# Will this change to a Trainium2 kernel pass its check?

The kernel runs 3 model parts in a row (aimv2, helium, llama1b) on the 8 cores of one Trainium2 chip. It is written with Tile and Bass and kept as a source tree under src/, which a build step joins into one file. The check builds it, runs it in the instruction-level simulator with the race detector on, and compares the outputs with a reference. The source before the change passes.

## The change

~~~diff
--- a/src/order.py
+++ b/src/order.py
@@ -9,11 +9,11 @@
     ("a.query_key", 1, 3, "act"), ("a.query_key", 0, 2, "act"),
     ("a.scores", 1), ("a.values", 0, "act"), ("a.scores", 2), ("a.values", 1, "dve"), ("a.query_key", 0, 3, "dve"), ("a.values", 2, "act"), ("a.norm", 1), ("a.values", 3, "dve"), ("a.turn_p", 1, "dve"),
     ("a.scores", 3), ("a.norm", 2), ("a.mix", 1), ("a.turn_p", 2, "act"), ("a.norm", 3), ("a.mix", 2), ("a.turn_p", 3, "dve"), ("g.turn",), ("a.mix", 3), ("a.gains", "a.w_g", 0), ("a.scores", 0), ("a.gains", "a.w_g", 1),
-    ("a.project", 1), ("a.gains", "a.w_u", 0), ("a.project", 2), ("a.gains", "a.w_u", 1), ("a.project", 3), ("load", 3), ("a.norm", 0), ("a.turn_p", 0, "act"), ("a.mix", 0), ("load", 6), ("h.diagonals",), ("consts.more", "select"), ("consts.more", "swap"), ("consts.more", "causal"),
-    ("a.squares_x1", 1), ("a.gate", 1), ("a.root_x1", 1), ("a.up", 1), ("a.activate", 1), ("a.squares_x1", 2), ("a.gate", 2), ("a.finish", 1), ("a.turn_hid", 1), ("a.root_x1", 2), ("a.down", 1), ("load", 3), ("a.up", 2), ("a.activate", 2), ("a.squares_x1", 3), ("a.gate", 3), ("a.finish", 2), ("a.turn_hid", 2), ("a.root_x1", 3), ("a.down", 2), ("core",), ("load", 2), ("a.fold", 1), ("a.project", 0), ("load", 1), ("a.up", 3), ("a.activate", 3),
-    ("h.fold", 0, "act"), ("h.fold", 1, "act"), ("a.finish", 3), ("h.fold", 2, "dve"), ("a.turn_hid", 3), ("h.fold", 3, "act"), ("a.down", 3), ("load", 1), ("h.fold", 4, "act"), ("h.first.tables",), ("h.fold", 5, "dve"), ("h.fold", 6, "act"), ("a.fold", 2), ("load", 2), ("h.fold", 7, "dve"),
-    ("h.squares", 0), ("h.first.query_key",), ("h.first.values",), ("h.root", 0), ("h.first.swap",), ("a.squares_x1", 0), ("a.gate", 0), ("h.first.scale",), ("h.first.rotate",), ("h.first.attend",), ("a.root_x1", 0), ("h.first.mix",), ("load", 2), ("h.multiply", 0), ("h.scale", 0), ("a.activate", 0), ("h.rotate", 0), ("a.fold", 3), ("load", 2), ("h.squares", 1), ("h.multiply", 1), ("h.turn", 0), ("h.root", 1), ("h.scale", 1), ("h.rotate", 1), ("h.scores", 0, 0), ("h.scores", 0, 1), ("h.first.collect",), ("load", 4), ("a.up", 0), ("h.turn", 1), ("h.norm", 0, 0), ("h.norm", 0, 1), ("h.turn_p", 0, 0, "act"), ("h.turn_p", 0, 1, "dve"), ("h.scores", 1, 0), ("h.scores", 1, 1), ("a.finish", 0), ("h.mix", 0), ("h.send_mix", 0), ("load", 4), ("h.squares", 2), ("h.multiply", 2), ("h.root", 2), ("a.turn_hid", 0),
+    ("a.project", 1), ("a.gains", "a.w_u", 0), ("warm", 2, 6), ("a.project", 2), ("a.gains", "a.w_u", 1), ("warm", 2, 6), ("a.project", 3), ("load", 9), ("warm", 3, 6), ("h.diagonals",), ("consts.more", "select"), ("consts.more", "swap"), ("consts.more", "causal"),
+    ("a.squares_x1", 1), ("a.gate", 1), ("a.up", 1), ("a.root_x1", 1), ("a.activate", 1), ("a.squares_x1", 2), ("a.gate", 2), ("a.finish", 1), ("a.turn_hid", 1), ("a.root_x1", 2), ("a.down", 1), ("load", 3), ("a.norm", 0), ("a.up", 2), ("a.turn_p", 0, "act"), ("a.activate", 2), ("a.squares_x1", 3), ("a.mix", 0), ("a.gate", 3), ("a.finish", 2), ("a.turn_hid", 2), ("a.root_x1", 3), ("core",), ("a.fold", 1), ("load", 4), ("a.down", 2), ("a.up", 3), ("a.activate", 3),
+    ("h.fold", 0, "act"), ("h.fold", 1, "act"), ("a.finish", 3), ("h.fold", 2, "dve"), ("a.turn_hid", 3), ("h.fold", 3, "act"), ("h.fold", 4, "act"), ("a.down", 3), ("h.first.tables",), ("h.fold", 5, "dve"), ("h.fold", 6, "act"), ("h.fold", 7, "dve"), ("a.fold", 2), ("load", 3),
+    ("h.squares", 0), ("h.first.query_key",), ("h.first.values",), ("h.root", 0), ("h.first.swap",), ("a.project", 0), ("h.first.scale",), ("h.first.rotate",), ("h.first.attend",), ("h.first.mix",), ("h.multiply", 0), ("h.scale", 0), ("h.rotate", 0), ("a.fold", 3), ("load", 3), ("h.squares", 1), ("h.multiply", 1), ("h.first.collect",), ("h.turn", 0), ("h.root", 1), ("h.scale", 1), ("h.scores", 0, 0), ("h.scores", 0, 1), ("h.rotate", 1), ("a.squares_x1", 0), ("a.gate", 0), ("a.root_x1", 0), ("h.norm", 0, 0), ("h.norm", 0, 1), ("h.turn", 1), ("h.turn_p", 0, 0, "act"), ("h.turn_p", 0, 1, "dve"), ("a.activate", 0), ("h.scores", 1, 0), ("h.scores", 1, 1), ("h.mix", 0), ("h.send_mix", 0), ("load", 6), ("a.up", 0), ("h.squares", 2),
     ("consts.more", "turn64"), ("consts.more", "lower"), ("consts.more", "upper"), ("l.clear",), ("consts.more", "pick"),
-    ("l.gather",), ("h.scale", 2), ("l.turn_keys", 0, "act"), ("h.norm", 1, 0), ("h.norm", 1, 1), ("l.root",), ("l.multiply",), ("h.turn_p", 1, 0, "act"), ("h.turn_p", 1, 1, "act"), ("a.down", 0), ("l.scale",), ("h.rotate", 2), ("h.mix", 1), ("h.send_mix", 1), ("load", 4), ("l.rotate",), ("l.turn_keys", 1, "dve"), ("h.turn", 2), ("l.spread",), ("l.turn_keys", 2, "act"), ("l.turn_keys", 3, "dve"), ("h.scores", 2, 0), ("h.scores", 2, 1), ("l.turn_keys", 4, "act"), ("l.turn_keys", 5, "dve"), ("h.norm", 2, 0), ("h.norm", 2, 1), ("l.turn_keys", 6, "act"), ("l.turn_keys", 7, "dve"), ("h.turn_p", 2, 0, "act"), ("h.turn_p", 2, 1, "act"), ("l.score",), ("h.mix", 2), ("h.send_mix", 2), ("l.softmax",), ("h.project", 0), ("h.send", 0), ("l.turn",), ("l.own",), ("l.mix",), ("l.project",), ("a.fold", 0), ("h.project", 1), ("h.send", 1), ("a.rows", 1, "act"), ("a.rows", 2, "act"), ("h.project", 2), ("h.send", 2), ("a.rows", 3, "act"), ("h.write", 0), ("l.add_up",), ("h.write", 1), ("a.rows", 0, "dve"), ("h.write", 2),
+    ("l.gather",), ("a.finish", 0), ("h.norm", 1, 0), ("h.norm", 1, 1), ("l.root",), ("l.multiply",), ("a.turn_hid", 0), ("h.turn_p", 1, 0, "act"), ("h.turn_p", 1, 1, "act"), ("l.scale",), ("h.multiply", 2), ("h.root", 2), ("l.rotate",), ("h.scale", 2), ("h.mix", 1), ("h.send_mix", 1), ("load", 6), ("l.turn_keys", 0, "act"), ("l.spread",), ("h.rotate", 2), ("a.down", 0), ("l.turn_keys", 1, "dve"), ("l.turn_keys", 2, "act"), ("h.turn", 2), ("l.turn_keys", 3, "dve"), ("l.turn_keys", 4, "act"), ("h.scores", 2, 0), ("h.scores", 2, 1), ("l.turn_keys", 5, "dve"), ("l.turn_keys", 6, "act"), ("l.turn_keys", 7, "dve"), ("l.score",), ("h.norm", 2, 0), ("h.norm", 2, 1), ("l.softmax",), ("h.turn_p", 2, 0, "act"), ("h.turn_p", 2, 1, "act"), ("h.project", 0), ("h.send", 0), ("l.turn",), ("l.own",), ("l.mix",), ("h.mix", 2), ("h.send_mix", 2), ("l.project",), ("a.fold", 0), ("h.project", 1), ("h.send", 1), ("a.rows", 1, "act"), ("a.rows", 2, "act"), ("h.project", 2), ("h.send", 2), ("a.rows", 3, "act"), ("h.write", 0), ("l.add_up",), ("h.write", 1), ("a.rows", 0, "dve"), ("h.write", 2),
 ]
 
~~~

## Review

The change reorders entries of the schedule in src/order.py, adds entries named warm, and changes the counts of the load entries. This call asks which files src/ holds.

~~~text
$ wc -l src/*
    1 src/NAME
   26 src/aimv2/attend.py
   18 src/aimv2/config.py
   56 src/aimv2/ffn.py
   11 src/aimv2/fold.py
   24 src/aimv2/loads.py
   23 src/aimv2/norm_in.py
   14 src/aimv2/outproj.py
   11 src/aimv2/output.py
   45 src/aimv2/plan.py
   19 src/aimv2/qkv.py
  206 src/build.py
   19 src/chunks.py
   77 src/common/arena.py
   36 src/common/columns.py
   51 src/common/consts.py
   13 src/common/dims.py
   56 src/common/exchange.py
   17 src/common/kit.py
    4 src/common/matmul.py
   28 src/common/norm.py
    9 src/common/order.py
   38 src/common/pipeline.py
   10 src/common/rope.py
    9 src/common/softmax.py
   21 src/common/stream.py
   12 src/common/transpose.py
    8 src/common/warm.py
   30 src/helium/attend.py
   17 src/helium/config.py
   72 src/helium/first.py
   21 src/helium/fold.py
   17 src/helium/loads.py
   19 src/helium/outproj.py
   51 src/helium/plan.py
   31 src/helium/qkv.py
   12 src/llama1b/cache.py
   18 src/llama1b/config.py
   17 src/llama1b/loads.py
   26 src/llama1b/mix.py
   28 src/llama1b/outproj.py
   44 src/llama1b/plan.py
   42 src/llama1b/qkv.py
   45 src/llama1b/scores.py
   25 src/main.py
   18 src/order.py
   17 src/received.py
    7 src/schedule.py
  111 src/steps.py
 1530 total
~~~

The listing gave src/common/arena.py as 77 lines. This call asks how memory is placed and what guards its reuse.

~~~text
$ cat -n src/common/arena.py | sed -n '1,77p'
1	from typing import NamedTuple
2	from src.common.dims import BANK, P, PSUM, SIZE
3	LIMIT = 190 * 1024
4	START, END = "start", "end"
5	class Buffer(NamedTuple):
6	    name: str
7	    shape: tuple
8	    dtype: object
9	    born: str
10	    dies: str
11	    count: int = 1
12	    rows: int = P
13	    shared: bool = False
14	    @property
15	    def bytes(self):
16	        n = SIZE[self.dtype]
17	        for d in self.shape:
18	            n *= d
19	        return -(-n // 32) * 32
20	    def life(self, index, order):
21	        def places(steps):
22	            if steps in (START, END):
23	                return [-1 if steps == START else len(order)]
24	            if steps.startswith("load:"):
25	                return loading(*map(int, steps.split(":")[1:]), order)
26	            every = self.count == 1 or self.shared
27	            mine = [i for i, s in enumerate(order) if s[0] in steps.split() and (every or s[1] == index)]
28	            assert mine, f"{self.name}: no step {steps} {index}"
29	            return mine
30	        return min(places(self.born)), max(places(self.dies))
31	def loading(first, end, order):
32	    places, done = [], 0
33	    for i, step in enumerate(order):
34	        if step[0] == "load":
35	            if done < end and done + step[1] > first:
36	                places.append(i)
37	            done += step[1]
38	    return places
39	def lay_out(buffers, order):
40	    placed, offsets = [], {}
41	    todo = [(b, i, *b.life(i, order)) for b in buffers for i in range(b.count)]
42	    todo.sort(key=lambda x: (x[2] - x[3], -x[0].bytes))
43	    for b, i, lo, hi in todo:
44	        assert lo <= hi, (b.name, i)
45	        start = 0
46	        for s, e in sorted((s, e) for s, e, l, h in placed if l <= hi and lo <= h):
47	            if start + b.bytes <= s:
48	                break
49	            start = max(start, e)
50	        placed.append((start, start + b.bytes, lo, hi))
51	        offsets[b.name, i] = start
52	    return offsets, max(e for _, e, _, _ in placed)
53	class Arena:
54	    def __init__(self, tc, stack, buffers, order):
55	        names = [b.name for b in buffers]
56	        assert len(set(names)) == len(names), "two buffers share a name"
57	        self.buffers = {b.name: b for b in buffers}
58	        self.offsets, top = lay_out(buffers, order)
59	        assert top <= LIMIT, f"the plan needs {top} bytes of SBUF"
60	        self.sbuf = stack.enter_context(tc.tile_pool(name="arena", bufs=1))
61	        self.psum = stack.enter_context(tc.tile_pool(name="banks", bufs=1, space=PSUM))
62	        self.tiles, self.turn = {}, {}
63	    def __call__(self, name, index=0):
64	        if (name, index) not in self.tiles:
65	            b = self.buffers[name]
66	            assert index < b.count, (name, index)
67	            label = name.replace(".", "_") + f"_{index}"
68	            self.tiles[name, index] = self.sbuf.tile([b.rows, *b.shape], b.dtype, name=label, offset=self.offsets[name, index])
69	        return self.tiles[name, index]
70	    def all_of(self, name):
71	        return [self(name, i) for i in range(self.buffers[name].count)]
72	    def tile_of(self, view):
73	        return next(t for t in self.tiles.values() if t[:].tensor.name == view.tensor.name)
74	    def bank(self, ring, shape, dtype):
75	        turn = self.turn[ring] = self.turn.get(ring, -1) + 1
76	        index = ring[turn % len(ring)]
77	        return self.psum.tile(list(shape), dtype, name=f"bank{index}", offset=index * BANK)
~~~

src/common/arena.py places each SBUF buffer from the places of its born and dies steps in the order, asserts lo <= hi and top <= LIMIT, and hands out PSUM banks in rings by turn. This call asks which buffers the first layer declares, with which born and dies steps.

~~~text
$ cat -n src/aimv2/plan.py | sed -n '1,45p'
1	from src.aimv2.config import HC, KD, KH, T, TILES
2	from src.chunks import loads
3	from src.common.arena import END, START, Buffer
4	from src.common.dims import BF16, CORES, F32, P
5	RECEIVED = [
6	    Buffer("a.mix_all", (KD, P), BF16, START, "a.project", TILES),
7	    Buffer("a.x1_all", (KD, P), BF16, START, "a.gate a.up", TILES),
8	    Buffer("a.part_all", (CORES, P), BF16, START, "a.fold", TILES),
9	    Buffer("a.y_all", (KD, P), BF16, START, END, TILES),
10	]
11	BUFFERS = RECEIVED + [
12	    Buffer("a.x", (KD * P,), BF16, START, "a.scale", TILES),
13	    Buffer("a.xr", (TILES, P), BF16, START, "a.project"),
14	    Buffer("a.stats", (2,), F32, "a.squares", "a.scale", TILES),
15	    Buffer("a.xn", (KD * P,), BF16, "a.squares", "a.turn", TILES),
16	    Buffer("a.hT", (KD, P), BF16, "a.turn", "a.query_key a.values", TILES, shared=True),
17	    Buffer("a.w_qkv", (KD, P), BF16, START, "a.query_key a.values", 3, shared=True),
18	    Buffer("a.w_o", (KD, P), BF16, START, "a.project"),
19	    Buffer("a.w_g", (KD // 2, HC), BF16, loads("a.hidden"), "a.gate", 2, shared=True),
20	    Buffer("a.w_u", (KD // 2, HC), BF16, loads("a.hidden"), "a.up", 2, shared=True),
21	    Buffer("a.w_d", (KD * P,), BF16, loads("a.hidden"), "a.down", KH, shared=True),
22	    Buffer("a.qT", (T,), BF16, "a.query_key", "a.scores"),
23	    Buffer("a.kT", (T,), BF16, "a.query_key", "a.scores"),
24	    Buffer("a.v", (TILES, P), BF16, "a.values", "a.mix"),
25	    Buffer("a.soft", (4,), F32, "a.scores", "a.norm", TILES),
26	    Buffer("a.p", (T,), BF16, "a.scores", "a.turn_p", TILES),
27	    Buffer("a.pT", (TILES, P), BF16, "a.turn_p", "a.mix", TILES),
28	    Buffer("a.mix", (P,), BF16, "a.mix", END, TILES),
29	    Buffer("a.x1", (P,), F32, "a.project", "a.fold", TILES),
30	    Buffer("a.x1_msg", (P,), BF16, "a.project", END, TILES),
31	    Buffer("a.sq", (KD, P), BF16, "a.squares_x1", "a.root_x1", TILES),
32	    Buffer("a.rms", (3,), F32, "a.root_x1", "a.finish", TILES),
33	    Buffer("a.tanh", (HC,), F32, "a.activate", "a.activate", TILES),
34	    Buffer("a.gate", (HC,), F32, "a.activate", "a.finish", TILES),
35	    Buffer("a.hid", (HC,), BF16, "a.finish", "a.turn_hid", TILES),
36	    Buffer("a.hidT", (KH, P), BF16, "a.turn_hid", "a.down", TILES),
37	    Buffer("a.part", (CORES, P), BF16, "a.down", END, TILES),
38	    Buffer("a.y_msg", (P,), BF16, "a.fold", END, TILES),
39	    Buffer("a.y_rows", (KD * P,), BF16, "a.rows", END, TILES),
40	]
41	IN, QK, V = (0, 1, 2, 5), (3, 4, 6, 7), (0, 1)
42	SCORE, PT, MIX = (2, 5), (6, 7), (3, 4)
43	OUT, SUMS = (0,), (2,)
44	GATE, UP, HIDT, DOWN = (3, 5), (4,), (0,), (0, 1)
45	FOLD, ROWS = (2,), (0, 1)
~~~

The listing gave src/common/order.py as 9 lines. This call asks what it does.

~~~text
$ cat -n src/common/order.py | sed -n '1,9p'
1	from concourse import mybir
2	E = mybir.EngineType
3	ALL = {E.PE, E.Activation, E.DVE, E.Pool, E.SP}
4	def in_written_order(tc):
5	    return tc.manual_schedule(engines=ALL)
6	def wait_for(tc, section, earlier):
7	    why = mybir.DependencyInfo(mybir.DependencyClass.Sync, mybir.DependencyReason.DATA)
8	    name = earlier.name if hasattr(earlier, "name") else earlier.ins.name
9	    tc.add_manual_dep(section, name, why, reason="queue policy")
~~~

MIX holds banks 3 and 4 and UP holds bank 4; the new order puts a.mix 0 between a.activate 2 and a.finish 2. This call asks which step reads the a.up bank last.

~~~text
$ cat -n src/aimv2/ffn.py | sed -n '1,56p'
1	from functools import partial
2	from src.aimv2.config import D, EPS, HC, KD, KH, ROOT, rows_of
3	from src.aimv2.plan import DOWN, GATE, HIDT, SUMS, UP
4	from src.common.dims import ACT, ALU, BF16, F32, P, cols
5	from src.common.exchange import SCATTER
6	from src.common.matmul import accumulate
7	from src.common.pipeline import Job
8	from src.common.norm import root_of_slots, squares_of_slots
9	from src.common.transpose import copy_out
10	def gains(kit, name, half):
11	    w, g, n = kit.arena(name, half), kit.arena("g.aimv2_g_m")[:, 0, :], KD // 2
12	    for k in range(n):
13	        kit.nc.vector.tensor_scalar(w[:, k, :], w[:, k, :], g[:, half * n + k : half * n + k + 1], None, ALU.mult)
14	def squares(kit, t):
15	    squares_of_slots(kit, kit.arena("a.sq", t), kit.arena("a.x1_all", t))
16	def root(kit, t):
17	    root_of_slots(kit, kit.arena("a.rms", t)[:, 0:1], kit.arena("a.sq", t)[:], SUMS, D, EPS)
18	def multiply(kit, t, weight, ring):
19	    arena = kit.arena
20	    x, n, bank = arena("a.x1_all", t), KD // 2, arena.bank(ring, [P, HC], F32)
21	    accumulate(kit, bank[:], [(x[:, k, :], arena(weight, k // n)[:, k % n, :]) for k in range(KD)])
22	    return bank
23	def gate(kit, t):
24	    kit.notes["gate", t] = multiply(kit, t, "a.w_g", GATE)
25	def up(kit, t):
26	    kit.notes["up", t] = multiply(kit, t, "a.w_u", UP)
27	def activate(kit, t):
28	    arena, nc, rms = kit.arena, kit.nc, kit.arena("a.rms", t)
29	    half, square, g = rms[:, 1:2], rms[:, 2:3], kit.notes["gate", t]
30	    nc.vector.tensor_scalar(half, rms[:, 0:1], ROOT / 2, None, ALU.mult)
31	    nc.vector.tensor_scalar(square, half, half, 2.0, ALU.mult, ALU.mult)
32	    tanh, lin = arena("a.tanh", t), arena("a.gate", t)
33	    nc.scalar.activation(tanh[:], g[:], ACT.Tanh, scale=half)
34	    nc.vector.scalar_tensor_tensor(lin[:], tanh[:], 1.0, g[:], ALU.add, ALU.mult)
35	def finish(kit, t):
36	    square, u = kit.arena("a.rms", t)[:, 2:3], kit.notes["up", t]
37	    kit.nc.vector.scalar_tensor_tensor(kit.arena("a.hid", t)[:], kit.arena("a.gate", t)[:], square, u[:], ALU.mult, ALU.mult)
38	def turn_hid(kit, t):
39	    hid, hidT = kit.arena("a.hid", t), kit.arena("a.hidT", t)
40	    bank = kit.arena.bank(HIDT, [P, KH, P], BF16)
41	    for f in range(KH):
42	        n = rows_of(f)
43	        kit.nc.tensor.transpose(bank[:n, f, :], hid[:, f * P : f * P + n], kit.const.eye[:])
44	    full = HC // P
45	    copy_out(kit, hidT[:, :full, :], bank[:, :full, :], "dve")
46	    copy_out(kit, hidT[: rows_of(full), full, :], bank[: rows_of(full), full, :], "act")
47	def down(kit, t):
48	    arena, jobs = kit.arena, []
49	    hidT, part = arena("a.hidT", t), arena("a.part", t)
50	    for half, engine in enumerate(("dve", "act")):
51	        bank, out = arena.bank(DOWN, [P, D // 2], F32), part[:, half * 4 : half * 4 + 4, :]
52	        pairs = [(hidT[: rows_of(f), f, :], arena("a.w_d", f)[: rows_of(f), cols(half, D // 2)]) for f in range(KH)]
53	        full = bank[:].rearrange("p (r c) -> p r c", c=P)
54	        jobs.append(Job(bank, bank[:], pairs).to(engine, partial(copy_out, kit, out, full, engine), part))
55	    kit.last_message = kit.pipelines.run("down", jobs)
56	    kit.exchange.send(arena("a.part_all", t)[:], part[:], SCATTER)
~~~

The plan gives SCORE banks 2 and 5, PT banks 6 and 7, and the new order moves a.norm 0 past a.gate 2. This call asks whether a.norm still reads the score bank.

~~~text
$ cat -n src/aimv2/attend.py | sed -n '1,26p'
1	from src.aimv2.config import T, TILES
2	from src.aimv2.plan import MIX, PT, SCORE
3	from src.common.dims import BF16, F32, P, cols
4	from src.common.exchange import SPREAD
5	from src.common.matmul import accumulate
6	from src.common.softmax import exponents, normalise
7	from src.common.transpose import copy_out, flip
8	def scores(kit, t):
9	    arena = kit.arena
10	    bank = arena.bank(SCORE, [P, T], F32)
11	    accumulate(kit, bank[:], [(arena("a.qT")[:, cols(t)], arena("a.kT")[:])])
12	    exponents(kit, arena("a.p", t)[:], bank[:], arena("a.soft", t))
13	def norm(kit, t):
14	    normalise(kit, kit.arena("a.p", t)[:], kit.arena("a.soft", t))
15	def turn_p(kit, t, engine):
16	    p = kit.arena("a.p", t)
17	    bank = kit.arena.bank(PT, [P, TILES, P], BF16)
18	    flip(kit, bank, [p[:, cols(j)] for j in range(TILES)])
19	    copy_out(kit, kit.arena("a.pT", t)[:], bank[:], engine)
20	def mix(kit, t):
21	    arena = kit.arena
22	    pT, v, out = arena("a.pT", t), arena("a.v"), arena("a.mix", t)
23	    bank = arena.bank(MIX, [P, P], F32)
24	    accumulate(kit, bank[:], [(v[:, j, :], pT[:, j, :]) for j in range(TILES)])
25	    kit.last_message = copy_out(kit, out[:], bank[:], "act")
26	    kit.exchange.send(arena("a.mix_all", t)[:], out[:], SPREAD)
~~~

a.norm holds no bank; a.activate reads the gate bank and a.finish the up bank. Hazards now: (A) a.mix 0 between a.up 2 and a.finish 2 on bank 4; (B) h.turn 1 between a.gate 0 and a.activate 0. This call asks which banks and engines h.turn uses.

~~~text
$ cat -n src/helium/qkv.py | sed -n '1,31p'
1	from src.common.dims import ACT, ALU, BF16, F32, P
2	from src.common.matmul import accumulate
3	from src.common.norm import root_of_slots, squares_of_slots
4	from src.common.rope import rotate
5	from src.common.transpose import copy_out, flip, scaled_copy
6	from src.helium.config import E, EPS, HEADS, KD, QKV, ROOT, SCALE, Y, source
7	from src.helium.plan import QKV_RING, SUMS, TURN
8	def squares(kit, i):
9	    squares_of_slots(kit, kit.arena("h.sq", i), kit.arena("a.y_all", source(i)))
10	def root(kit, i):
11	    rms = kit.arena("h.rms", i)
12	    root_of_slots(kit, rms[:, 0:1], kit.arena("h.sq", i)[:], SUMS, Y, EPS)
13	    kit.nc.gpsimd.tensor_scalar(rms[:, 1:2], rms[:, 0:1], ROOT, None, ALU.mult)
14	def multiply(kit, i):
15	    y, w = kit.arena("a.y_all", source(i)), kit.arena("h.w")
16	    bank = kit.notes["qkv", i] = kit.arena.bank(QKV_RING, [P, QKV], F32)
17	    return accumulate(kit, bank[:], [(y[:, k, :], w[:, k, :]) for k in range(KD)])
18	def scale(kit, i):
19	    kit.nc.scalar.activation(kit.arena("h.qkv", i)[:], kit.notes["qkv", i][:], ACT.Copy, scale=kit.arena("h.rms", i)[:, 1:2])
20	def rotate_heads(kit, i):
21	    arena, n = kit.arena, HEADS + 1
22	    qkv, prod, qk = arena("h.qkv", i), arena("h.prod", i), arena("h.qk", i)
23	    halves = lambda ap: [ap.rearrange("p (h two e) -> p h two e", h=n, two=2)[:, :, c] for c in range(2)]
24	    cos, sin = (arena("h.angles")[:, c, i : i + 1, :].to_broadcast([P, n, E // 2]) for c in range(2))
25	    rotate(kit, halves(qk[:].rearrange("p h e -> p (h e)")), halves(qkv[:, : n * E]), cos, sin, [prod[:, c] for c in range(4)])
26	def turn(kit, i):
27	    arena, n = kit.arena, HEADS + 1
28	    qk, out = arena("h.qk", i), arena.bank(TURN, [P, n, P], BF16)
29	    flip(kit, out, [qk[:, h, :] for h in range(n)])
30	    scaled_copy(kit, arena("h.qT", i)[:], out[:, :HEADS, :], SCALE, "act")
31	    copy_out(kit, arena("h.kT")[:, i, :], out[:, HEADS, :], "dve")
~~~

Hazards A and B turn on what a tile slot waits for when a later reader of the old tile stands behind the new tile. This call asks where the documentation speaks of release and of deadlock.

~~~text
$ grep -rnE '[Dd]eadlock|released|release of|manual_schedule' docs
(library or docs, not printed)
~~~

The grep pointed to docs/trainium-docs/programming-models/02-tile.md lines 184 to 206: inside a manual schedule region the written order holds on each engine that the region lists, and the compile stops with a deadlock where an instruction needs a pool slot and only an instruction written after it on its own engine frees that slot. This call asks for every ring with bank 5 in it.

~~~text
$ grep -rnE '\(3, 5\)|\(5,\)|, 5\)|\b5\)' src
src/aimv2/plan.py:41:IN, QK, V = (0, 1, 2, 5), (3, 4, 6, 7), (0, 1)
src/aimv2/plan.py:42:SCORE, PT, MIX = (2, 5), (6, 7), (3, 4)
src/aimv2/plan.py:44:GATE, UP, HIDT, DOWN = (3, 5), (4,), (0,), (0, 1)
src/common/consts.py:28:        memset(self.minus_half[:], -0.5)
src/llama1b/plan.py:44:OUT, SUM, Y = (6,), (5,), (2, 7)
src/helium/plan.py:48:QKV_RING, TURN, SUMS = (3, 4), (5,), (2,)
src/helium/plan.py:49:SCORE, PT, MIX = (0, 1), (2, 5), (2,)
~~~

This call asks which engines flip, copy_out and scaled_copy put their instructions on, since a.gate 0 is released by an activation and a vector instruction of a.activate 0.

~~~text
$ grep -rnE . src/common/transpose.py
1:from src.common.dims import ACT, ALU, P
2:def flip(kit, bank, blocks, rows=P):
3:    for i, block in enumerate(blocks):
4:        kit.last_matmul = kit.nc.tensor.transpose(bank[: block.free_size(), i, :rows], block, kit.const.eye[:rows, :rows])
5:def copy_out(kit, out, in_, engine):
6:    if engine == "act":
7:        return kit.nc.scalar.copy(out, in_)
8:    return kit.nc.vector.tensor_copy(out, in_)
9:def scaled_copy(kit, out, in_, factor, engine):
10:    if engine == "act":
11:        return kit.nc.scalar.activation(out, in_, ACT.Copy, scale=factor)
12:    return kit.nc.vector.tensor_scalar(out, in_, factor, None, ALU.mult)
~~~

This call asks what frees a tile placed with an offset.

~~~text
$ cat -n docs/trainium-docs/programming-models/02-tile.md | sed -n '38,66p'
(library or docs, not printed)
~~~

By the docs page, Tile holds back the first write of a tile placed with an offset until the last use of every tile that was written to those bytes before it. This call asks whether schedule.py reorders or filters the entries of ORDER before they are issued.

~~~text
$ grep -rnE . src/schedule.py
1:from src.common.order import in_written_order
2:from src.steps import STEPS
3:def run(kit, order):
4:    with in_written_order(kit.tc):
5:        for name, *args in order:
6:            STEPS[name](kit, *args)
7:    kit.stream.finish()
~~~

src/schedule.py runs ORDER unchanged in one written-order region; no other ring is (3, 5). A complete layout was not computed, so the SBUF limit stays open and likely holds. Hazard A is likely a stall on bank 4 and hazard B a cycle on bank 5. What does the check of the changed kernel report?

## Verdict

1. The change reorders ORDER, adds warm steps and regroups loads. src/schedule.py keeps the order per engine; the arena recomputes SBUF lives.
2. Weightiest: bank 5. GATE is (3, 5), and src/ has no other ring (3, 5). a.gate runs for tiles 1, 2, 3, 0, so a.gate 0 takes bank 5. Its readers are the Tanh on nc.scalar and the vector product in a.activate 0 (ffn.py lines 33 and 34). TURN is (5,).
3. Before, a.activate 0 stood ahead of h.turn 0, so bank 5 was free for it and for h.turn 1. Now h.turn 1 stands between a.gate 0 and a.activate 0.
4. The transposes of h.turn 1 must wait for the last use of the gate tile. The scaled copy of h.turn 1 is on the scalar engine (helium/qkv.py line 30), needs those transposes and precedes the Tanh there. Tanh waits behind the copy, the copy for the transposes, the transposes for Tanh: a cycle.
5. a.mix 0 takes bank 4 (fourth turn of (3, 4)) before a.finish 2 reads the up tile. That read is on the vector engine, which a.mix 0 does not occupy: likely a stall.
6. Open: the SBUF limit, the warm steps and the regrouped loads; they likely hold.

Forecast: deadlock.

## The check

~~~text
tile_stack_aimv2_helium_llama1b.py: 47 modules, 1372 lines
E   concourse.bass_interp.DeadlockException: Deadlock detected!
E   Tile bank4_848 (needed by I-849, InstMatmult from src/common/matmul.py:4) is waiting for a slot of tag 'offset=8192 bytes=2048 bufs=1 align_bytes=32' of pool 'banks' (bufs=1); all of that tag's slots are held by bank4_822.
E   Tile h_w_o_0_901 (needed by I-3336, InstRemoteWaitInc from src/common/stream.py:15) is waiting for a slot of tag 'offset=79296 bytes=2048 bufs=1 align_bytes=32' of pool 'arena' (bufs=1); all of that tag's slots are held by a_sq_3_844.
E   Tile a_hid_2_865 (needed by I-866, InstTensorScalarPtr from src/aimv2/ffn.py:37) is waiting for a slot of tag 'offset=82752 bytes=704 bufs=1 align_bytes=32' of pool 'arena' (bufs=1); live tiles on the bytes of that tag's free slots: a_pT_0_836.
E   If the tiles on a line above must be live at the same time, raise bufs= for their tag or give some of them another tag.
E   If tiles on the same bytes must be live at the same time, give one of them other bytes, for example with offset= or a larger ring window.
Core 0 deadlocked waiting for tile slot bank4_848 (space=PSUM, bytes=262144, tag=Some("offset=8192 bytes=2048 bufs=1 align_bytes=32_banks_98")) in I-849
Core 0 deadlocked waiting for tile slot h_w_o_0_901 (space=SB, bytes=262144, tag=Some("offset=79296 bytes=2048 bufs=1 align_bytes=32_arena_95")) in I-3336
Core 0 deadlocked waiting for tile slot a_hid_2_865 (space=SB, bytes=90112, tag=Some("offset=82752 bytes=704 bufs=1 align_bytes=32_arena_95")) in I-866
(cores stuck: [0]; every core's waits and its program are in check.log)
1 failed
~~~

## Finding the cause

The check reported a deadlock at the build, on hazard A, which the verdict had weighed as a likely stall: the missed link is that a_hid_2 lies on bytes of a_pT_0. Hazard B stands on its lines but does not appear in the message. Does swapping the turn of two rings in src/aimv2/plan.py, lines 42 and 44, let the new order run?

bank4_848, the bank of a.mix 0, waits for bank4_822, the bank of a.up 2. MIX (3, 4) on its fourth turn and UP (4,) both give bank 4. Its last reader is a.finish 2 (src/aimv2/ffn.py line 37), which writes a_hid_2, on bytes of a_pT_0; a_pT_0 is held until a.mix 0 has read it. The change moved a.mix 0 from before a.gate 1 to between a.up 2 and a.finish 2, which closed the cycle. By the same change h.turn 1 (TURN, bank 5) came between a.gate 0 (fourth turn of GATE, bank 5) and a.activate 0: the scalar copy of h.turn 1 stands ahead of the Tanh that reads the bank. Reversing both rings puts a.mix 0 and a.gate 0 on bank 3.

~~~diff
--- a/src/aimv2/plan.py
+++ b/src/aimv2/plan.py
@@ -39,8 +39,8 @@
     Buffer("a.y_rows", (KD * P,), BF16, "a.rows", END, TILES),
 ]
 IN, QK, V = (0, 1, 2, 5), (3, 4, 6, 7), (0, 1)
-SCORE, PT, MIX = (2, 5), (6, 7), (3, 4)
+SCORE, PT, MIX = (2, 5), (6, 7), (4, 3)
 OUT, SUMS = (0,), (2,)
-GATE, UP, HIDT, DOWN = (3, 5), (4,), (0,), (0, 1)
+GATE, UP, HIDT, DOWN = (5, 3), (4,), (0,), (0, 1)
 FOLD, ROWS = (2,), (0, 1)
 
~~~

The build likely finds an order and the check should pass. At a.mix 0 the gate tile of a.gate 2 on bank 3 has been read by a.activate 2, and a.gate 0 on bank 3 follows h.scale 0. MIX now shares its turn count with CACHE (4, 3), but four turns leave the parity of both rings as it was.

~~~text
tile_stack_aimv2_helium_llama1b.py: 47 modules, 1372 lines
Relative error of output 0 in the simulator: 4.051e-03
Relative error of output 1 in the simulator: 6.469e-03
Relative error of output 2 in the simulator: 7.904e-03
1 passed
~~~

The fix was run again with one part left out at a time (lines of the changed kernel):
- src/aimv2/plan.py:42: needed; without it: E   concourse.bass_interp.DeadlockException: Deadlock detected!
- src/aimv2/plan.py:44: needed; without it: E   concourse.bass_interp.DeadlockException: Deadlock detected!

## Why

The change put a.mix 0 between a.up 2 and a.finish 2. In src/aimv2/plan.py the fourth turn of MIX (3, 4) is bank 4, the bank of UP, so bank4_848 waited for bank4_822. The last reader of bank4_822, a.finish 2, writes a_hid_2, which waited for the bytes of a_pT_0, and a.mix 0 reads a_pT_0: a cycle. The first failing build names both waits. With both rings reversed the kernel passed; with either line left out it deadlocked. Those two outputs, as printed, name no tile, so the second cycle, on bank 5 with h.turn 1 between a.gate 0 and a.activate 0, is likely, not isolated.

In the first failing build a.mix 0 took a bank whose earlier tile had a reader written after a.mix 0; in the source before and in the version that passed, it did not.

Read before the verdict: src/common/arena.py:1-77, src/aimv2/plan.py:1-45, src/common/order.py:1-9, src/aimv2/ffn.py:1-56, src/aimv2/attend.py:1-26, src/helium/qkv.py:1-31, docs/trainium-docs/programming-models/02-tile.md:38-66.
